# Will this change to a Trainium2 kernel pass its check?

The kernel runs 3 model parts in a row (tinystar, lstm, stablelm) on the 8 cores of one Trainium2 chip. It is written with Tile and Bass and kept as a source tree under src/, which a build step joins into one file. The check builds it, runs it in the instruction-level simulator with the race detector on, and compares the outputs with a reference. The source before the change passes.

## The change

~~~diff
--- a/src/duet.py
+++ b/src/duet.py
@@ -65,27 +65,28 @@
             steps.run(lanes, arena, c, ls, n, self.exchange, self.turn(5), pieces, sends)
             if n == 3:
                 norm.power(lanes, c, sl, self.exchange.cc.last_trigger)
-        with Section(lanes, "last_rows") as s:
+        with Section(lanes, "queries") as s:
             s.act.mark(lanes.nc.scalar.activation(c.spark[:], c.minus_half[:], Act.Exp))
             s.done(s.act, c.spark, c.minus_half)
+            self.stream.pump(s, len(self.stream.loads) - self.stream.sent)
             heads.spread(s, self.arena, self.c, self.sl)
-            self.stream.pump(s, len(self.stream.loads) - self.stream.sent)
-            self.project(3)(s)
+        self.decode()
         outputs.rows(self.exchange, ls, 3)
         outputs.store_tokens()
         outputs.store_rows()
-        self.decode()
         for half in range(2):
             self.exchange.gather(sl.mixall[half][:].rearrange("p r u b -> p r (u b)"), sl.mixt[half][:].rearrange("p u b -> p (u b)"))
         for half in range(2):
             output.run(lanes, arena, c, sl, half)
-        self.exchange.gather(sl.y2all[:], sl.y2[:])
+            rows = slice(half * 64, half * 64 + 64)
+            self.exchange.gather(sl.y2all[rows], sl.y2[rows])
     def decode(self):
         with Section(self.lanes, "decode") as s:
             d = attend.Decode(s, self.arena, self.c, self.sl)
             d.prepare()
             for g in range(4):
                 d.scores(g)
+            self.project(3)(s)
             for g in range(4):
                 d.rows(g)
                 d.top(g)
--- a/src/schedule.py
+++ b/src/schedule.py
@@ -14,7 +14,7 @@
 from src.tinystar import layers as tinystar
 from src.tinystar import load as tinystar_load
 from src.tinystar.plan import Plan as TinystarPlan
-SENDS = 2 + STEPS + STEPS + 1 + 1 + STEPS // 2 + 2 + 1
+SENDS = 2 + STEPS + STEPS + 1 + 1 + STEPS // 2 + 2 + 2
 def all_loads(ins, c, ts, ls, sl):
     first, second = tinystar_load.loads(ins, ts, 0), tinystar_load.loads(ins, ts, 1)
     halves = stablelm_load.cache(sl.keys, ins["stablelm_k_past"], 2)
@@ -49,5 +49,7 @@
                 stablelm_load.columns(s, arena, c, sl, 4)
         tinystar.run(lanes, arena, c, ts, stream, exchange, ins, between, before_last, keys)
         Duet(lanes, arena, c, ls, sl, keys, stream, exchange).run(ts.x, outputs)
-    nc.sync.dma_start(out=outs[2][:, :], in_=sl.y2all[:].rearrange("b r n -> b (r n)"))
+    for half in range(2):
+        rows = slice(half * 64, half * 64 + 64)
+        nc.sync.dma_start(out=outs[2][rows, :], in_=sl.y2all[rows].rearrange("b r n -> b (r n)"))
 
--- a/src/stablelm/plan.py
+++ b/src/stablelm/plan.py
@@ -36,7 +36,8 @@
         self.turned = late.take("sl_turned", [P, GROUPS, P], F32)
         self.back = late.take("sl_back", [P, GROUPS, P], BF16)
         self.weights = late.take("sl_weights", [P, GROUPS, P], BF16)
-        self.px = [late.take(f"sl_px{g}", [P, 2, 8, PER], BF16) for g in range(GROUPS)]
+        self.px = [late.take(f"sl_px{g}", [P, 2, 8, PER], BF16) for g in range(GROUPS - 1)]
+        self.px.append(arena.region("act", skip=43904).take("sl_px3", [P, 2, 8, PER], BF16))
         self.y2all = late.take("sl_y2all", [P, 8, OWN], BF16)
         self.ht = arena.region("act", skip=26112).take("sl_ht", [P, KT, P], BF16)
         late = arena.region("act", skip=26112)
~~~

## Review

The change moves project(3) into the decode section, splits the y2 gather in two and moves sl_px3 to act offset 43904. This read of src/duet.py is to find what run() orders around these points before the change.

~~~text
$ cat -n src/duet.py | sed -n '1,80p'
1	from src.common import norm
2	from src.common.order import Section
3	from src.common.types import Act
4	from src.lstm import cell, project, start, steps
5	from src.stablelm import attend, heads, load, output
6	class Duet:
7	    def __init__(self, lanes, arena, c, ls, sl, keys, stream, exchange):
8	        self.lanes, self.arena, self.c, self.ls, self.sl, self.stream, self.exchange = lanes, arena, c, ls, sl, stream, exchange
9	        self.keys = keys
10	        self.own = [lanes.dma(f"own{i}") for i in range(5)]
11	    def turn(self, n):
12	        return lambda s: self.keys.turn(s, n)
13	    def pump(self, n):
14	        return lambda s: self.stream.pump(s, n)
15	    def drive(self, i, quarters, step=(0, 1)):
16	        return lambda s: cell.drive(s, self.arena, self.c, self.ls, i, quarters, step)
17	    def second_drive(self, s):
18	        s.pe.wait(s.dve, s.dve.n)
19	        self.drive(0, range(4), (1,))(s)
20	    def by_step(self, n):
21	        return lambda s: s.give(("inputs", n // 2), s.dve, cell.by_step(s, s.dve, self.ls, n // 2, n % 2))
22	    def own_inputs(self, i):
23	        def piece(s):
24	            s.sp.wait(s.dve, s.dve.n)
25	            project.own_columns(s, self.c, self.ls, i, self.own[i])
26	        return piece
27	    def project(self, i):
28	        return lambda s: project.pair(s, self.arena, self.c, self.ls, i, 7)
29	    def first_rows(self, s):
30	        project.first_rows(s, self.arena, self.c, self.ls, 6)
31	    def statistics(self, s):
32	        heads.statistics(s, self.sl)
33	        load.own_input(s, self.c, self.sl, self.own[4])
34	    def turned(self, s):
35	        heads.turned(s, self.arena, self.c, self.sl)
36	    def qkv(self, part):
37	        return lambda s: heads.project(s, self.arena, self.c, self.sl, part)
38	    def rotate(self, s):
39	        heads.rotate(s, self.sl)
40	    def pieces(self):
41	        low, high = (0, 1), (2, 3)
42	        return (
43	            (self.pump(2), self.second_drive, self.own_inputs(0), self.by_step(2), self.by_step(3), self.drive(1, low), self.turn(3)),
44	            (self.pump(2), self.own_inputs(1), self.drive(1, high), self.turn(6)),
45	            (self.pump(2), self.project(0), self.first_rows, self.by_step(4), self.by_step(5), self.drive(2, low)),
46	            (self.pump(2), self.own_inputs(2), self.drive(2, high), self.statistics, self.turn(5)),
47	            (self.pump(2), self.by_step(6), self.by_step(7), self.drive(3, low), self.turned),
48	            (self.pump(2), self.own_inputs(3), self.drive(3, high), self.qkv(0), self.turn(3)),
49	            (self.pump(2), self.project(1), self.qkv(1)),
50	            (self.pump(2), self.project(2), self.qkv(2), self.rotate),
51	        )
52	    def sends(self):
53	        ls, sl, gather = self.ls, self.sl, self.exchange.gather
54	        inputs = lambda n: lambda: start.send_inputs(ls, self.exchange, n)
55	        rows = lambda i: lambda: self.outputs.rows(self.exchange, ls, i)
56	        tokens = lambda: self.outputs.tokens(self.exchange, ls)
57	        return ((inputs(4),), (inputs(5),), (lambda: gather(sl.x[:], ls.first[:]), inputs(6)), (inputs(7),), (rows(0),), (), (rows(1),),
58	                (rows(2), tokens))
59	    def run(self, x, outputs):
60	        self.outputs = outputs
61	        lanes, arena, c, ls, sl = self.lanes, self.arena, self.c, self.ls, self.sl
62	        start.turned(lanes, arena, c, ls, x, self.exchange)
63	        start.start_state(lanes, arena, c, ls)
64	        for n, (pieces, sends) in enumerate(zip(self.pieces(), self.sends())):
65	            steps.run(lanes, arena, c, ls, n, self.exchange, self.turn(5), pieces, sends)
66	            if n == 3:
67	                norm.power(lanes, c, sl, self.exchange.cc.last_trigger)
68	        with Section(lanes, "last_rows") as s:
69	            s.act.mark(lanes.nc.scalar.activation(c.spark[:], c.minus_half[:], Act.Exp))
70	            s.done(s.act, c.spark, c.minus_half)
71	            heads.spread(s, self.arena, self.c, self.sl)
72	            self.stream.pump(s, len(self.stream.loads) - self.stream.sent)
73	            self.project(3)(s)
74	        outputs.rows(self.exchange, ls, 3)
75	        outputs.store_tokens()
76	        outputs.store_rows()
77	        self.decode()
78	        for half in range(2):
79	            self.exchange.gather(sl.mixall[half][:].rearrange("p r u b -> p r (u b)"), sl.mixt[half][:].rearrange("p u b -> p (u b)"))
80	        for half in range(2):
~~~

The printed lines show project(3) before decode() inside section last_rows, and outputs.rows after it; the changed order keeps outputs.rows after project(3) but after decode. This read is to find project.pair, its PSUM bank and engine order.

~~~text
$ cat -n src/lstm/project.py | sed -n '1,80p'
1	import concourse.bass as bass
2	from src.common import moves
3	from src.common.types import P, Alu
4	from src.lstm.config import FT, KT, SEQS
5	def own_columns(s, c, p, i, lane):
6	    src = p.xs[i][:, :, bass.ds(c.pid % FT, 1), :].rearrange("p t f b -> p t (f b)")
7	    s.load(lane, p.xown[:, 2 * i:2 * i + 2, :], src, p.xown, p.xs[i])
8	def pair(s, arena, c, p, i, bank):
9	    nc = s.lanes.nc
10	    ps = arena.bank(bank)[:, 0:2 * SEQS]
11	    s.claim(s.pe, bank)
12	    for k in range(KT):
13	        last = nc.tensor.matmul(ps, lhsT=p.w_own[:, k, :], rhs=p.state[i][:, :, k, :], start=k == 0, stop=k == KT - 1)
14	    n = s.pe.mark(last)
15	    s.dve.wait(s.pe, n)
16	    n = s.dve.mark(nc.vector.scalar_tensor_tensor(p.yt[:].rearrange("p t b -> p (t b)"), ps, p.b_own[:, 0:1],
17	                                                  p.xown[:, 2 * i:2 * i + 2, :].rearrange("p t b -> p (t b)"), Alu.add, Alu.add))
18	    s.pe.wait(s.dve, n)
19	    ps = arena.bank16(bank)[0:SEQS, 0:2 * P]
20	    n = moves.turn(s, c, ps, [p.yt[:, t, :] for t in range(2)])
21	    s.give(bank, s.act, moves.copy_after(s, s.act, p.y1[i][:].rearrange("p t u -> p (t u)"), ps, (s.pe, n)))
22	    s.done(s.pe, p.w_own, p.state[i], p.yt, c.ident, arena.pairs[bank // 2])
23	    s.done(s.dve, p.yt, p.b_own, p.xown, arena.pairs[bank // 2])
24	    s.hand(s.act, p.y1[i])
25	    s.done(s.act, arena.pairs[bank // 2])
26	def first_rows(s, arena, c, p, bank):
27	    ps = arena.bank16(bank)[:, 0:P]
28	    s.claim(s.pe, bank)
29	    n = moves.turn(s, c, ps, [p.yt[:].rearrange("p t b -> p (t b)")[:, 0:P]])
30	    s.give(bank, s.dve, moves.copy_after(s, s.dve, p.first[:], ps, (s.pe, n)))
31	    s.done(s.pe, p.yt)
32	    s.hand(s.dve, p.first)
~~~

The lines of src/duet.py call decode() after last_rows, and the diff shows it creating attend.Decode. This read is to find which PSUM banks, engines and waits the decode uses around scores, rows and top.

~~~text
$ cat -n src/stablelm/attend.py | sed -n '1,80p'
1	from src.common import moves
2	from src.common.types import P, Act, Alu, Axis
3	from src.stablelm.config import CHUNK, E, GROUPS, HEADS, OWN, PER, SCALE
4	from src.stablelm.heads import regroup
5	class Decode:
6	    def __init__(self, s, arena, c, p):
7	        self.s, self.nc, self.arena, self.c, self.p = s, s.lanes.nc, arena, c, p
8	        self.scored, self.turned, self.weighed, self.spreads, self.mixed, self.taken = ({} for _ in range(6))
9	    def prepare(self):
10	        s, p = self.s, self.p
11	        for px in p.px:
12	            s.dve.mark(self.nc.vector.memset(px[:], 0.0))
13	        s.done(s.dve, *p.px)
14	    def scores(self, g):
15	        s, nc, p = self.s, self.nc, self.p
16	        ps = self.arena.bank(g)
17	        for keys in p.keys[2 * g:2 * g + 2]:
18	            s.claim(s.pe, ("turned", keys.name))
19	        for b in range(g * PER, (g + 1) * PER):
20	            keys = p.keys[b // CHUNK]
21	            for pair in range(2):
22	                at = (2 * (b % PER) + pair) * 8
23	                last = nc.tensor.matmul(ps[:, at:at + 8], lhsT=keys[:, b % CHUNK, pair * P:(pair + 1) * P], rhs=p.qx[:, :, b],
24	                                        start=at == 0, stop=at == 504, skip_group_check=True)
25	        self.scored[g] = s.pe.mark(last)
26	        s.done(s.pe, p.qx, self.arena.pairs[g // 2], *p.keys[2 * g:2 * g + 2])
27	    def rows(self, g):
28	        s, nc, p = self.s, self.nc, self.p
29	        src = self.arena.bank(g).rearrange("p (b r h s) -> p h r s b", r=2, h=HEADS, s=2)
30	        out = p.quarters[:, g, :].rearrange("p (r s b) -> p r s b", r=2, s=2)
31	        for h, lane in enumerate((s.act, s.dve, s.act, s.dve)):
32	            rows = slice(h * PER, (h + 1) * PER)
33	            moves.copy_after(s, lane, out[rows], src[rows, h], (s.pe, self.scored[g]))
34	            s.done(lane, p.quarters, self.arena.pairs[g // 2])
35	        s.dve.wait(s.act, s.act.n)
36	        s.dve.wait_self()
37	        s.dve.mark(nc.vector.transpose(p.turned[:, g, :], p.quarters[:, g, :]))
38	    def top(self, g):
39	        s, nc, p = self.s, self.nc, self.p
40	        base = p.stat[:, 1, g:g + 1]
41	        s.dve.wait_self()
42	        s.dve.mark(nc.vector.reduce_max(base, p.turned[:, g, :], axis=Axis.X))
43	        s.dve.wait_self()
44	        self.turned[g] = s.dve.mark(nc.vector.tensor_scalar(base, base, p.stat[:, 0, g:g + 1], -SCALE, Alu.max, Alu.mult))
45	    def weigh(self, g):
46	        s, nc, p = self.s, self.nc, self.p
47	        col = lambda i: p.stat[:, i, g:g + 1]
48	        s.act.wait(s.dve, self.turned[g])
49	        s.act.mark(nc.scalar.activation(p.weights[:, g, :], p.turned[:, g, :], Act.Exp, bias=col(1), scale=SCALE, accum_out=col(3)))
50	        self.weighed[g] = s.act.mark(nc.scalar.activation(col(2), col(0), Act.Exp, bias=col(1), scale=SCALE))
51	    def spread(self, g):
52	        s, nc, p = self.s, self.nc, self.p
53	        col = lambda i: p.stat[:, i, g:g + 1]
54	        s.dve.wait(s.act, self.weighed[g])
55	        s.dve.mark(nc.vector.tensor_tensor(col(4), col(3), col(2), Alu.add))
56	        s.dve.wait_self()
57	        s.dve.mark(nc.vector.reciprocal(col(4), col(4)))
58	        s.dve.wait_self()
59	        s.dve.mark(nc.vector.tensor_scalar(p.weights[:, g, :], p.weights[:, g, :], col(4), None, Alu.mult))
60	        s.dve.mark(nc.vector.tensor_tensor(col(5), col(2), col(4), Alu.mult))
61	        s.dve.wait_self()
62	        s.dve.mark(nc.vector.transpose(p.back[:, g, :], p.weights[:, g, :]))
63	        s.dve.wait_self()
64	        src = p.back[:, g, :].rearrange("p (r s b) -> p r s b", r=2, s=2)
65	        out = p.px[g][:].rearrange("p r (h s) b -> p h r s b", s=2)
66	        for h in range(HEADS):
67	            lane = s.dve if h == 1 else s.act
68	            rows = slice(h * PER, (h + 1) * PER)
69	            if h == 0:
70	                lane.wait(s.dve, s.dve.n)
71	            self.spreads.setdefault(g, {})[lane] = moves.copy(s, lane, out[rows, h], src[rows])
72	        s.done(s.act, p.turned, p.stat, p.weights, p.back, p.px[g])
73	        s.done(s.dve, p.turned, p.stat, p.weights, p.back, p.px[g])
74	    def mix(self, g):
75	        s, nc, p = self.s, self.nc, self.p
76	        s.claim(s.pe, 4 + g)
77	        for lane, n in self.spreads[g].items():
78	            s.pe.wait(lane, n)
79	        ps = self.arena.bank(4 + g)[:, 0:8 * PER]
80	        for b in range(g * PER, (g + 1) * PER):
~~~

The change moves sl_px3 to region act with skip 43904. This read of src/stablelm/plan.py is to find the regions, offsets and neighbours of the px tiles and y2all.

~~~text
$ cat -n src/stablelm/plan.py | sed -n '1,80p'
1	from src.common.types import BF16, F32, P
2	from src.stablelm.config import BATCH, CHUNK, GROUPS, HALF, HEADS, KT, OWN, PER, ROT, RUN
3	KB = 1024
4	VALUES = (("ring", 18 * KB), ("ring", 27 * KB), ("ring", 36 * KB), ("ring", 45 * KB), ("raw", 0), ("ring", 0), ("ring", 54 * KB), ("raw", 8 * KB))
5	class Plan:
6	    def __init__(self, arena):
7	        const = arena.region("const", skip=14 * KB + 512)
8	        self.rows = const.take("sl_rows", [2 * KT, P], BF16)
9	        self.vec = const.take("sl_vec", [P, 2 * KT], F32)
10	        self.bias = const.take("sl_bias", [1, 3 * OWN], BF16)
11	        self.cs16 = const.take("sl_cs16", [P, 4, ROT], BF16)
12	        self.cs = const.take("sl_cs", [P, 4, ROT], F32)
13	        self.stack = const.take("sl_stack", [P, OWN // HEADS], BF16)
14	        self.place = const.take("sl_place", [P, PER], F32)
15	        self.quarter = const.take("sl_quarter", [P, GROUPS], F32)
16	        self.w = [arena.region("ring", skip=skip * KB).take(f"sl_w{n}", [P, KT, OWN], BF16) for n, skip in (("q", 0), ("k", 9), ("v", 54))]
17	        self.w_o = arena.region("ring", skip=9 * KB).take("sl_w_o", [P, KT, OWN], BF16)
18	        keys = arena.region("keys")
19	        self.keys = [keys.take(f"sl_k{i}", [P, CHUNK, RUN], BF16) for i in range(BATCH // CHUNK)]
20	        self.values = [arena.region(name, skip=skip).take(f"sl_v{i}", [P, CHUNK, RUN], BF16) for i, (name, skip) in enumerate(VALUES)]
21	        early = arena.region("act")
22	        self.x = early.take("sl_x", [P, 8, P], BF16)
23	        self.xown = early.take("sl_xown", [P, OWN], BF16)
24	        self.st = early.take("sl_st", [P, 2, 6], F32)
25	        self.mv = early.take("sl_mv", [P, 2], F32)
26	        self.rstd = early.take("sl_rstd", [P, 1], F32)
27	        self.stat = early.take("sl_stat", [P, 8, GROUPS], F32)
28	        early = arena.region("act", skip=3 * KB)
29	        self.qkv = early.take("sl_qkv", [P, 3 * OWN], F32)
30	        self.rot = early.take("sl_rot", [P, 2, 8 * 2 * ROT], F32)
31	        self.qd = early.take("sl_qd", [P, HEADS, P], BF16)
32	        self.qx = early.take("sl_qx", [P, 8, BATCH], BF16)
33	        self.xn = arena.region("act", skip=43904).take("sl_xn", [P, HALF], BF16)
34	        late = arena.region("act", skip=12 * KB)
35	        self.quarters = late.take("sl_quarters", [P, GROUPS, P], F32)
36	        self.turned = late.take("sl_turned", [P, GROUPS, P], F32)
37	        self.back = late.take("sl_back", [P, GROUPS, P], BF16)
38	        self.weights = late.take("sl_weights", [P, GROUPS, P], BF16)
39	        self.px = [late.take(f"sl_px{g}", [P, 2, 8, PER], BF16) for g in range(GROUPS)]
40	        self.y2all = late.take("sl_y2all", [P, 8, OWN], BF16)
41	        self.ht = arena.region("act", skip=26112).take("sl_ht", [P, KT, P], BF16)
42	        late = arena.region("act", skip=26112)
43	        self.m1 = late.take("sl_m1", [P, HEADS, P], BF16)
44	        self.mix32 = late.take("sl_mix32", [P, OWN], F32)
45	        self.mixb = late.take("sl_mixb", [P, OWN], BF16)
46	        self.mixt = [late.take(f"sl_mixt{i}", [P, 2, P // 2], BF16) for i in range(2)]
47	        self.y2 = late.take("sl_y2", [P, OWN], BF16)
48	        self.conv = late.take("sl_conv", [P, 2, P], F32)
49	        self.mixall = [late.take(f"sl_mixall{i}", [P, 8, 2, P // 2], BF16) for i in range(2)]
~~~

The lines of plan.py show sl_xn at act offset 43904, the place that the changed sl_px3 takes, and sl_mixall ending the late region. This read is to find what the rest of attend.py does with px, stat and the section closings.

~~~text
$ cat -n src/stablelm/attend.py | sed -n '74,140p'
74	    def mix(self, g):
75	        s, nc, p = self.s, self.nc, self.p
76	        s.claim(s.pe, 4 + g)
77	        for lane, n in self.spreads[g].items():
78	            s.pe.wait(lane, n)
79	        ps = self.arena.bank(4 + g)[:, 0:8 * PER]
80	        for b in range(g * PER, (g + 1) * PER):
81	            values, at = p.values[b // CHUNK], b % PER * 8
82	            s.arrived(s.pe, values)
83	            for pair in range(2):
84	                last = nc.tensor.matmul(ps[:, at:at + 8], lhsT=values[:, b % CHUNK, pair * P:(pair + 1) * P], rhs=p.px[g][:, pair, :, b % PER],
85	                                        start=at == 0 and pair == 0, stop=b % PER == PER - 1 and pair == 1, skip_group_check=True)
86	        self.mixed[g] = s.pe.mark(last)
87	        s.done(s.pe, p.px[g], self.arena.pairs[2 + g // 2], *p.values[2 * g:2 * g + 2])
88	    def take(self, g):
89	        s, p = self.s, self.p
90	        src = self.arena.bank(4 + g)[:, 0:8 * PER].rearrange("p (b h s) -> p s h b", h=HEADS, s=2)
91	        counts = []
92	        for t, lane in enumerate((s.act, s.dve)):
93	            rows = slice(t * E, (t + 1) * E)
94	            counts.append((lane, moves.copy_after(s, lane, p.m1[rows, :, g * PER:(g + 1) * PER], src[rows, t], (s.pe, self.mixed[g]))))
95	            s.done(lane, p.m1, self.arena.pairs[2 + g // 2])
96	        self.taken[g] = counts
97	    def new_weights(self, half):
98	        rows = slice(half * 64, half * 64 + 64)
99	        self.s.dve.wait_self()
100	        self.regrouped = regroup(self.s, self.p, self.arena.bank(2 + half), self.p.stat[:, 5, :], self.p.stat[:, 6, :], half, rows)
101	    def finish(self, half):
102	        s, nc, p = self.s, self.nc, self.p
103	        rows = slice(half * 64, half * 64 + 64)
104	        for lane, n in (*self.taken[2 * half], *self.taken[2 * half + 1]):
105	            s.pe.wait(lane, n)
106	        ps = self.arena.bank(half)[rows, 0:OWN]
107	        for h in range(HEADS):
108	            last = nc.tensor.matmul(ps[:, h * E:(h + 1) * E], lhsT=p.m1[:, h, rows], rhs=p.stack[:], start=h == 0, stop=h == 3, skip_group_check=True)
109	        n = s.pe.mark(last)
110	        heads = lambda t: t.rearrange("p (h e) -> p h e", e=E)
111	        new = heads(p.qkv[rows, 2 * OWN:])
112	        s.dve.wait_self()
113	        s.dve.mark(nc.vector.tensor_tensor(heads(p.mix32[rows, :]), new, p.stat[rows, 6, :].unsqueeze(2).to_broadcast([64, HEADS, E]), Alu.mult))
114	        s.dve.wait_self()
115	        s.dve.wait(s.pe, n)
116	        n = s.dve.mark(nc.vector.tensor_tensor(p.mixb[rows, :], p.mix32[rows, :], ps, Alu.add))
117	        s.pe.wait(s.dve, n)
118	        out = self.arena.bank16(2 + half)[:, 0:P]
119	        n = moves.turn(s, self.c, out, [p.mixb[rows, u * P:(u + 1) * P] for u in range(2)], rows)
120	        moves.copy_after(s, s.dve, p.mixt[half][:].rearrange("p u b -> p (u b)"), out, (s.pe, n))
121	        s.done(s.pe, p.m1, p.stack, p.mixb, self.c.ident, *self.arena.pairs[0:2])
122	        s.hand(s.dve, p.mixt[half])
123	        s.done(s.dve, p.mix32, p.mixb, p.stat, p.qkv, *self.arena.pairs[0:2])
~~~

The Decode lines show px zeroed in prepare and read in mix. This look is to find every region call with its skip, so that the tenants of act near offset 43904 can be compared.

~~~text
$ grep -rnE 'region\(|def take|late\.take|early\.take' src
src/tinystar/start.py:29:    gap = arena.region("act", skip=36 * 1024).take("gap", [P, 2 * P], F32)
src/tinystar/plan.py:6:        act = arena.region("act")
src/tinystar/plan.py:10:        act = arena.region("act", skip=12 * 1024)
src/tinystar/plan.py:31:        const = arena.region("const", skip=2048)
src/tinystar/plan.py:33:        late = arena.region("act", skip=43904)
src/tinystar/plan.py:35:        self.maskt = late.take("ts_maskt", [P, 2, P], BF16)
src/tinystar/plan.py:40:        ring = arena.region("ring")
src/common/arena.py:15:    def take(self, name, shape, dtype):
src/common/arena.py:31:    def region(self, name, skip=0):
src/common/stream.py:23:    def take(self):
src/common/consts.py:7:        region = arena.region("const")
src/common/consts.py:12:        scratch = arena.region("ring")
src/lstm/plan.py:5:        early = arena.region("act", skip=3072)
src/lstm/plan.py:6:        self.xt = [early.take(f"ls_xt{n}", [P, 8, FT * PER], BF16) for n in range(STEPS)]
src/lstm/plan.py:7:        act = arena.region("act", skip=12 * 1024)
src/lstm/plan.py:19:        self.y0 = arena.region("act", skip=46080).take("y0", [P, FT * P], BF16)
src/lstm/plan.py:20:        const = arena.region("const", skip=11 * 1024)
src/lstm/plan.py:24:        raw = arena.region("raw")
src/lstm/plan.py:27:        self.h0 = [arena.region("ring", skip=(8 + 9 * i) * 1024).take(f"ls_h0{i}", [SEQS, HID // 2], BF16) for i in range(2)]
src/lstm/plan.py:28:        late = arena.region("ring", skip=62 * 1024)
src/lstm/plan.py:29:        self.c0 = late.take("ls_c0", [SEQS, P], BF16)
src/lstm/plan.py:30:        self.b_row = late.take("ls_b_row", [1, P], BF16)
src/lstm/plan.py:31:        self.first = late.take("ls_first", [P, P], BF16)
src/stablelm/plan.py:7:        const = arena.region("const", skip=14 * KB + 512)
src/stablelm/plan.py:16:        self.w = [arena.region("ring", skip=skip * KB).take(f"sl_w{n}", [P, KT, OWN], BF16) for n, skip in (("q", 0), ("k", 9), ("v", 54))]
src/stablelm/plan.py:17:        self.w_o = arena.region("ring", skip=9 * KB).take("sl_w_o", [P, KT, OWN], BF16)
src/stablelm/plan.py:18:        keys = arena.region("keys")
src/stablelm/plan.py:20:        self.values = [arena.region(name, skip=skip).take(f"sl_v{i}", [P, CHUNK, RUN], BF16) for i, (name, skip) in enumerate(VALUES)]
src/stablelm/plan.py:21:        early = arena.region("act")
src/stablelm/plan.py:22:        self.x = early.take("sl_x", [P, 8, P], BF16)
src/stablelm/plan.py:23:        self.xown = early.take("sl_xown", [P, OWN], BF16)
src/stablelm/plan.py:24:        self.st = early.take("sl_st", [P, 2, 6], F32)
src/stablelm/plan.py:25:        self.mv = early.take("sl_mv", [P, 2], F32)
src/stablelm/plan.py:26:        self.rstd = early.take("sl_rstd", [P, 1], F32)
src/stablelm/plan.py:27:        self.stat = early.take("sl_stat", [P, 8, GROUPS], F32)
src/stablelm/plan.py:28:        early = arena.region("act", skip=3 * KB)
src/stablelm/plan.py:29:        self.qkv = early.take("sl_qkv", [P, 3 * OWN], F32)
src/stablelm/plan.py:30:        self.rot = early.take("sl_rot", [P, 2, 8 * 2 * ROT], F32)
src/stablelm/plan.py:31:        self.qd = early.take("sl_qd", [P, HEADS, P], BF16)
src/stablelm/plan.py:32:        self.qx = early.take("sl_qx", [P, 8, BATCH], BF16)
(58 lines in all)
~~~

The plan lines use GROUPS, HALF, PER, OWN and P in the shapes. This look is to find their values, so that sizes can be computed.

~~~text
$ grep -rnE '^[A-Z0-9_, ]+ = ' src
src/main.py:2:EIGHT = ("core_a", "core_b", "hbm")
src/tinystar/config.py:1:LAYERS = 2
src/tinystar/config.py:2:TOKENS, D, HEADS, E, FFN = 1024, 768, 12, 64, 3072
src/tinystar/config.py:3:KT = D // 128
src/tinystar/config.py:4:EPS = 1e-5
src/tinystar/config.py:5:SCALE = 0.125
src/tinystar/config.py:6:NEG = -1e30
src/tinystar/config.py:7:JT = 8
src/tinystar/config.py:8:HALF = D // 2
src/tinystar/config.py:9:GROUPS, PER = 3, 4
src/tinystar/config.py:10:ROWS = 32
src/tinystar/config.py:11:G_A, B_A, G_M, B_M, B_UP, B_Q, B_KV = 0, 6, 12, 18, 24, 48, 60
src/tinystar/config.py:12:VECTORS = 61
src/tinystar/ffn.py:7:UP_BANKS = (4, 5, 0, 1, 4, 5)
src/tinystar/attend.py:6:PASS = (3, 1, 2, 0)
src/schedule.py:17:SENDS = 2 + STEPS + STEPS + 1 + 1 + STEPS // 2 + 2 + 1
src/common/arena.py:2:KB = 1024
src/common/arena.py:3:SIZES = {F32: 4, BF16: 2, U8: 1}
src/common/arena.py:4:REGIONS = {
src/common/arena.py:11:END = 160 * KB + 47616
src/common/stream.py:1:RING = 10
src/common/types.py:2:F32, BF16, U8 = mybir.dt.float32, mybir.dt.bfloat16, mybir.dt.uint8
src/common/types.py:4:CORES = 8
src/common/types.py:5:P = 128
src/common/types.py:6:GROUPS = [list(range(CORES))]
src/lstm/config.py:1:STEPS, SEQS, HID = 8, 96, 1024
src/lstm/config.py:2:KT = HID // 128
src/lstm/config.py:3:FT = 6
src/lstm/config.py:4:FIRST_I, PER = 32, 12
src/lstm/config.py:5:GATES = (0, 1, 3, 2)
src/lstm/config.py:6:IN, FORGET, OUT, CELL = range(4)
src/lstm/config.py:7:PITCH = 256
src/lstm/config.py:8:EARLY = 4
src/build.py:13:SRC = Path(__file__).resolve().parent
src/build.py:14:NAME = (SRC / "NAME").read_text().strip()
src/build.py:15:FUNCS = (ast.FunctionDef, ast.AsyncFunctionDef, ast.Lambda)
src/build.py:16:COMPS = (ast.ListComp, ast.SetComp, ast.DictComp, ast.GeneratorExp)
src/build.py:155:LOADED = {}
src/stablelm/config.py:1:BATCH, D, HEADS, E, PAST = 128, 2048, 4, 64, 128
src/stablelm/config.py:2:HALF = D // 2
(52 lines in all)
~~~

The region list names lstm/plan.py tiles in act, notably y0 at 46080; the plan lines printed before it put sl_xn at 43904. This read is to find those tiles' sizes and where yt, xown, y1 and state sit.

~~~text
$ cat -n src/lstm/plan.py | sed -n '1,50p'
1	from src.common.types import BF16, F32, P
2	from src.lstm.config import FT, HID, KT, PER, SEQS, STEPS
3	class Plan:
4	    def __init__(self, arena):
5	        early = arena.region("act", skip=3072)
6	        self.xt = [early.take(f"ls_xt{n}", [P, 8, FT * PER], BF16) for n in range(STEPS)]
7	        act = arena.region("act", skip=12 * 1024)
8	        self.state = [act.take(f"ls_state{i}", [P, 2, KT, SEQS], BF16) for i in range(4)]
9	        self.h0t = act.take("ls_h0t", [P, KT, SEQS], BF16)
10	        self.xs = [act.take(f"ls_xs{i}", [P, 2, FT, SEQS], BF16) for i in range(4)]
11	        self.xown = act.take("ls_xown", [P, STEPS, SEQS], BF16)
12	        self.send = [act.take(f"ls_send{i}", [P, SEQS], BF16) for i in range(2)]
13	        self.cell = [act.take(f"ls_cell{i}", [P, SEQS], F32) for i in range(2)]
14	        self.gate = act.take("ls_gate", [P, 4, SEQS], F32)
15	        self.prod = act.take("ls_prod", [P, 2, SEQS], F32)
16	        self.xsend = act.take("ls_xsend", [P, STEPS, FT, PER], BF16)
17	        self.yt = act.take("ls_yt", [P, 2, SEQS], BF16)
18	        self.y1 = [act.take(f"ls_y1{i}", [SEQS, 2, P], BF16) for i in range(4)]
19	        self.y0 = arena.region("act", skip=46080).take("y0", [P, FT * P], BF16)
20	        const = arena.region("const", skip=11 * 1024)
21	        self.w_own = const.take("ls_w_own", [P, KT, P], BF16)
22	        self.b_in = const.take("ls_b_in", [1, 4 * P], BF16)
23	        self.b_own = const.take("ls_b_own", [P, 1], F32)
24	        raw = arena.region("raw")
25	        self.w_in = raw.take("ls_w_in", [P, KT, 4 * P], BF16)
26	        self.w_back = raw.take("ls_w_back", [P, KT, 4 * P], BF16)
27	        self.h0 = [arena.region("ring", skip=(8 + 9 * i) * 1024).take(f"ls_h0{i}", [SEQS, HID // 2], BF16) for i in range(2)]
28	        late = arena.region("ring", skip=62 * 1024)
29	        self.c0 = late.take("ls_c0", [SEQS, P], BF16)
30	        self.b_row = late.take("ls_b_row", [1, P], BF16)
31	        self.first = late.take("ls_first", [P, P], BF16)
~~~

The constants list stopped short of the later stablelm values. This read of src/stablelm/config.py is to find GROUPS, PER, OWN, CHUNK, RUN and KT.

~~~text
$ cat -n src/stablelm/config.py | sed -n '1,20p'
1	BATCH, D, HEADS, E, PAST = 128, 2048, 4, 64, 128
2	HALF = D // 2
3	KT = D // 128
4	OWN = HEADS * E
5	RUN = 4 * E
6	GROUPS, PER = 4, 32
7	CHUNK = 16
8	ROT = 8
9	EPS = 1e-6
10	SCALE = 0.125
~~~

From the printed sizes, old sl_px3 spanned act bytes 21504 to 22528, the start of ls_state3; the new one starts at 43904, where ls_y13 ends. The decode and last_rows code uses s.claim, give, hand, done and arrived without showing their meaning. This read of src/common/order.py is to find what each guards.

~~~text
$ cat -n src/common/order.py | sed -n '1,80p'
1	class Lane:
2	    def __init__(self, engine, sem):
3	        self.engine, self.sem, self.n, self.seen = engine, sem, 0, {}
4	    def mark(self, inst, by=1):
5	        inst.then_inc(self.sem, by)
6	        self.n += by
7	        return self.n
8	    def wait(self, other, n):
9	        if n > self.seen.get(other, 0):
10	            self.engine.wait_ge(other.sem, n)
11	            self.seen[other] = n
12	    def wait_self(self):
13	        self.wait(self, self.n)
14	class Lanes:
15	    def __init__(self, tc):
16	        nc = tc.nc
17	        self.tc, self.nc = tc, nc
18	        self.pe = Lane(nc.tensor, tc.alloc_semaphore("lane_pe"))
19	        self.act = Lane(nc.scalar, tc.alloc_semaphore("lane_act"))
20	        self.dve = Lane(nc.vector, tc.alloc_semaphore("lane_dve"))
21	        self.pool = Lane(nc.gpsimd, tc.alloc_semaphore("lane_pool"))
22	        self.sp = Lane(nc.sync, None)
23	        self.dmas = []
24	    def dma(self, name):
25	        lane = Lane(None, self.tc.alloc_semaphore(name))
26	        self.dmas.append(lane)
27	        return lane
28	class Section:
29	    def __init__(self, lanes, name):
30	        self.lanes, self.name, self.keys, self.credits, self.arrivals = lanes, name, {}, {}, {}
31	        self.ends, self.hands = {}, []
32	        self.pe, self.act, self.dve, self.pool, self.sp = lanes.pe, lanes.act, lanes.dve, lanes.pool, lanes.sp
33	    def _all(self):
34	        return [self.pe, self.act, self.dve, self.pool, self.sp, *self.lanes.dmas]
35	    def __enter__(self):
36	        for lane in self._all():
37	            lane.n, lane.seen = 0, {}
38	        self.guard = self.lanes.tc.tile_critical(name=self.name, done=self.keys)
39	        self.guard.__enter__()
40	        return self
41	    def done(self, lane, *tensors):
42	        self.ends.setdefault(lane, {}).update((t.name, t) for t in tensors)
43	    def hand(self, lane, *tensors, skip=0):
44	        self.hands.append((lane, lane.n + skip, tensors))
45	    def give(self, what, lane, n=None):
46	        self.credits.setdefault(what, []).append((lane, lane.n if n is None else n))
47	    def claim(self, lane, *what):
48	        for one in what:
49	            for other, n in self.credits.pop(one, ()):
50	                lane.wait(other, n)
51	    def arrived(self, lane, tensor):
52	        for dma, n in self.arrivals.get(tensor.name, ()):
53	            lane.wait(dma, n)
54	    def load(self, lane, out, in_, *tensors, engine=None, run=None):
55	        cap = {"max_dma_last_dim": run} if run else {}
56	        n = lane.mark((engine or self.lanes.nc.sync).dma_start(out=out, in_=in_, **cap), 16)
57	        if tensors:
58	            self.done(lane, *tensors)
59	        return n
60	    def __exit__(self, *args):
61	        if args[0] is None:
62	            for lane, n, tensors in self.hands:
63	                self.keys.setdefault((lane.sem, min(n, lane.n)), []).extend(t[:] for t in tensors)
64	            for lane in self._all():
65	                if lane.n:
66	                    self.keys.setdefault((lane.sem, lane.n), []).extend(t[:] for t in self.ends.get(lane, {}).values())
67	        return self.guard.__exit__(*args)
~~~

The diff splits the last gather of y2 by half after each output.run. Which rows of y2 does output.run write for each half, on which banks, and which guards does it set?

~~~text
$ cat -n src/stablelm/output.py | sed -n '1,60p'
1	from src.common.order import Section
2	from src.common.types import P, Alu
3	from src.common.warm import warm
4	from src.stablelm.config import KT, OWN
5	WARM = 8
6	def run(lanes, arena, c, p, half):
7	    nc = lanes.nc
8	    rows = slice(half * 64, half * 64 + 64)
9	    with Section(lanes, f"output{half}") as s:
10	        ps = arena.bank(4 + half)[rows, 0:OWN]
11	        for k in range(KT):
12	            last = nc.tensor.matmul(ps, lhsT=p.mixall[half][:, k // 2, k % 2, :], rhs=p.w_o[:, k, :], start=k == 0, stop=k == KT - 1)
13	        n = s.pe.mark(last)
14	        s.dve.wait(s.pe, n)
15	        s.dve.mark(nc.vector.tensor_tensor(p.y2[rows, :], p.xown[rows, :], ps, Alu.add))
16	        if half == 0:
17	            warm(s, arena, 6, c.ident[:], p.w_o[:, 0:2, :], WARM)
18	            s.done(s.pe, c.ident)
19	        s.done(s.pe, p.w_o, p.mixall[half], arena.pairs[2])
20	        s.done(s.dve, p.y2, p.xown, arena.pairs[2])
~~~

output.run writes 64 y2 rows per half. Which gather calls exist, for the SENDS count, and does one already send fewer than 128 rows?

~~~text
$ grep -rnE 'gather\(|send_inputs|SENDS|exchange\.cc' src
src/duet.py:54:        inputs = lambda n: lambda: start.send_inputs(ls, self.exchange, n)
src/duet.py:57:        return ((inputs(4),), (inputs(5),), (lambda: gather(sl.x[:], ls.first[:]), inputs(6)), (inputs(7),), (rows(0),), (), (rows(1),),
src/duet.py:67:                norm.power(lanes, c, sl, self.exchange.cc.last_trigger)
src/duet.py:79:            self.exchange.gather(sl.mixall[half][:].rearrange("p r u b -> p r (u b)"), sl.mixt[half][:].rearrange("p u b -> p (u b)"))
src/duet.py:82:        self.exchange.gather(sl.y2all[:], sl.y2[:])
src/outputs.py:12:        exchange.gather(self.y0[:, :, :], ls.y0[:])
src/outputs.py:14:        exchange.gather(self.y1[i][:, :, :], ls.y1[i][:].rearrange("b t u -> b (t u)"))
src/tinystar/layers.py:7:        exchange.gather(p.kvall[l][:], p.kv[:])
src/schedule.py:17:SENDS = 2 + STEPS + STEPS + 1 + 1 + STEPS // 2 + 2 + 1
src/schedule.py:43:    with Exchange(tc, SENDS, buffers) as exchange:
src/common/exchange.py:13:    def gather(self, every, mine, pattern="R p f -> S p R f", hold=False):
src/lstm/start.py:24:        send_inputs(p, exchange, n, hold=n == 1)
src/lstm/start.py:25:def send_inputs(p, exchange, n, hold=False):
src/lstm/start.py:26:    exchange.gather(p.xt[n][:], p.xsend[:, n].rearrange("p f b -> p (f b)"), hold=hold)
src/lstm/steps.py:23:    exchange.gather(p.state[i][:, t], p.send[t][:])
~~~

The last lines list the gather calls; ls.y1 already sends 96 rows, SEQS in lstm/config.py, and no listed send starts at row 64, so that row offset stays unproven. The read lines settle state3 against px3, bank 7, and y2all against m1. What does the check print?

## Verdict

1. project(3) moves into decode, after the px memsets. By the sizes in lstm/plan.py, ls_state3 spans act 12288+3*3072=21504 to 24576. Old sl_px3 began at 21504, so its memset could have overwritten part of the state. New sl_px3 spans 43904 to 44928, after ls_y13 (ends 43904) and before y0 (46080). sl_px2 ends at 21504, so these tiles stay apart.
2. Bank 7: project.pair waits PE to DVE and back (project.py 15 to 18), and gives the bank on ACT (line 21); mix(3) claims it (attend.py 76).
3. New y2all spans 21504 to 25600, clear of sl_m1 at 26112. A peer's first y2 half needs this core's mixt0; its copy on DVE follows the DVE wait for project(3)'s matmuls on PE. The remote write therefore cannot overtake the read of ls_state3.
4. ls_y13 is handed at its ACT count, and outputs.rows follows decode. mixall ends at 34816, below ls_xown at 35328.
5. One more gather matches the SENDS increase by one. output.run writes y2 rows by half. A 64-row send starting at row 64 was not proven legal, and the wait between send 0 and output1 on shared y2 was not fully read; both remain open, likely harmless.

Forecast: passes.

## The check

~~~text
tile_stack_tinystar_lstm_stablelm.py: 35 modules, 1530 lines
Relative error of output 0 in the simulator: 4.693e-03
Relative error of output 1 in the simulator: 4.977e-03
Relative error of output 2 in the simulator: 6.113e-03
1 passed
~~~

## What the pass rests on

The check printed 1 passed, with errors of 4.693e-03, 4.977e-03 and 6.113e-03. The choice likely to matter most is sl_px3 at 43904, away from ls_state3. This look searches the libraries for the conflicting-read message and the race detector's error.

~~~text
$ grep -rnE 'potentially conflicting|RaceCondition|uninitialized' lib/concourse
(library or docs, not printed)
~~~

The decode body after the change holds both accesses, on different engines: in what order do prepare, scores, project(3), rows, mix and finish now stand in src/duet.py?

~~~text
$ cat -n src/duet.py | sed -n '66,110p'
66	            if n == 3:
67	                norm.power(lanes, c, sl, self.exchange.cc.last_trigger)
68	        with Section(lanes, "queries") as s:
69	            s.act.mark(lanes.nc.scalar.activation(c.spark[:], c.minus_half[:], Act.Exp))
70	            s.done(s.act, c.spark, c.minus_half)
71	            self.stream.pump(s, len(self.stream.loads) - self.stream.sent)
72	            heads.spread(s, self.arena, self.c, self.sl)
73	        self.decode()
74	        outputs.rows(self.exchange, ls, 3)
75	        outputs.store_tokens()
76	        outputs.store_rows()
77	        for half in range(2):
78	            self.exchange.gather(sl.mixall[half][:].rearrange("p r u b -> p r (u b)"), sl.mixt[half][:].rearrange("p u b -> p (u b)"))
79	        for half in range(2):
80	            output.run(lanes, arena, c, sl, half)
81	            rows = slice(half * 64, half * 64 + 64)
82	            self.exchange.gather(sl.y2all[rows], sl.y2[rows])
83	    def decode(self):
84	        with Section(self.lanes, "decode") as s:
85	            d = attend.Decode(s, self.arena, self.c, self.sl)
86	            d.prepare()
87	            for g in range(4):
88	                d.scores(g)
89	            self.project(3)(s)
90	            for g in range(4):
91	                d.rows(g)
92	                d.top(g)
93	                d.weigh(g)
94	                if g:
95	                    d.spread(g - 1)
96	            d.spread(3)
97	            for g in range(3):
98	                d.mix(g)
99	            d.new_weights(0)
100	            d.new_weights(1)
101	            d.take(0)
102	            d.take(1)
103	            d.finish(0)
104	            d.mix(3)
105	            d.take(2)
106	            d.take(3)
107	            d.finish(1)
~~~

The decode lines show prepare first and project(3) after the scores, not which check raises first. With sl_px3 alone back at act 21504, does a bad read, a race or something else end the run?

The new offset 43904 keeps sl_px3 off the first 1024 bytes of ls_state3. prepare zeroes sl_px3 on DVE at the start of the decode body, and project(3) reads ls_state3 on PE later in that body, where Tile adds no order between aliases. At 21504 the zeros would cover part of the final state before project(3) reads it, after the four score groups. The read should find bytes last written through sl_px3, or else the race detector should name the unordered DVE write and PE read.

~~~diff
--- a/src/stablelm/plan.py
+++ b/src/stablelm/plan.py
@@ -37,7 +37,7 @@
         self.back = late.take("sl_back", [P, GROUPS, P], BF16)
         self.weights = late.take("sl_weights", [P, GROUPS, P], BF16)
         self.px = [late.take(f"sl_px{g}", [P, 2, 8, PER], BF16) for g in range(GROUPS - 1)]
-        self.px.append(arena.region("act", skip=43904).take("sl_px3", [P, 2, 8, PER], BF16))
+        self.px.append(arena.region("act", skip=21504).take("sl_px3", [P, 2, 8, PER], BF16))
         self.y2all = late.take("sl_y2all", [P, 8, OWN], BF16)
         self.ht = arena.region("act", skip=26112).take("sl_ht", [P, KT, P], BF16)
         late = arena.region("act", skip=26112)
~~~

A bad read is likely: a PE matmul of project(3) reads ls_state3 and the message should say potentially conflicting with sl_px3, likely on several workers. A data race between the DVE memset and that matmul is the second possibility.

~~~text
tile_stack_tinystar_lstm_stablelm.py: 35 modules, 1530 lines
E   concourse.bass_interp.WorkerRaceCondition: Worker process crashed during simulation: 5 (exit code 1)
E   Worker 5 raised bass_rust.RaceCondition: Single-core race (core 4)
E   WRITE(timed_kernel/sl_px3_225) without proper synchronization with prior op READ(timed_kernel/ls_state3_149) which is PE instruction #1956, but this WRITE is only synchronized with PE instructions through #1699.
E   Prior Instruction I-3597 :  PE Matmult wait:S[DMAHOSTGEN1_88]>=96 out=[dt.float32@banks67_set+512:[[1024, 128], [1, 192]]] in=[dt.bfloat16@timed_kernel/ls_state3_149_set:[[1536, 128], [768, 2], [1, 96]], dt.bfloat16@timed_kernel/ls_w_own_169_set:[[1024, 128], [1, 128]]] start_tensor_calc=True stop_tensor_calc=False tile_size=(128, 128) tile_position=(0, 0)  layer=timed_kernel
E   Current Instruction I-3340 : DVE Memset wait:S[DMAHOSTGEN1_88]>=96 out=[dt.uint32@timed_kernel/sl_px3_225_set:[[256, 128], [1, 256]]] mode=Const constant=0  update:S[lane_dve]++1 layer=timed_kernel
E   Prior READ AP: PhysicalAccessPattern(ap=[[1536, 128], [768, 2], [1, 96]], offset=0, dtype=dt.bfloat16, dynamic_ap_info=None, memref='timed_kernel/ls_state3_149', memsetref='timed_kernel/ls_state3_149_set', shape_register=None, bass_ap=None)
E   Current WRITE AP: PhysicalAccessPattern(ap=[[256, 128], [1, 256]], offset=0, dtype=dt.uint32, dynamic_ap_info=None, memref='timed_kernel/sl_px3_225', memsetref='timed_kernel/sl_px3_225_set', shape_register=None, bass_ap=None)
E   Shadow view of prior READ:2303
E   Shadow view of current WRITE:2304
E   Prior Instruction Traceback:
E     File "test_sim_stack_tinystar_lstm_stablelm.py", line 1161, in test_tile_stack_tinystar_lstm_stablelm
E       _rtest()
E     File "test_sim_stack_tinystar_lstm_stablelm.py", line 867, in test_tile_stack_tinystar_lstm_stablelm
E       _ret = tile_stack_tinystar_lstm_stablelm_kernel(tc, ins, outs)
E     File "src/main.py:9, in tile_stack_tinystar_lstm_stablelm_kernel
E       schedule__run(tc, ins, outs)
E     File "src/schedule.py:51, in schedule__run
E       duet__Duet(lanes, arena, c, ls, sl, keys, stream, exchange).run(ts.x, outputs)
E     File "src/duet.py:73, in run
E       self.decode()
E     File "src/duet.py:89, in decode
E       self.project(3)(s)
E     File "src/duet.py:28, in <lambda>
E       return lambda s: lstm_project__pair(s, self.arena, self.c, self.ls, i, 7)
E     File "src/lstm/project.py:13, in lstm_project__pair
E       last = nc.tensor.matmul(ps, lhsT=p.w_own[:, k, :], rhs=p.state[i][:, :, k, :], start=k == 0, stop=k == lstm_config__KT - 1)
E   Current Instruction Traceback:
E     File "test_sim_stack_tinystar_lstm_stablelm.py", line 1161, in test_tile_stack_tinystar_lstm_stablelm
E       _rtest()
E     File "test_sim_stack_tinystar_lstm_stablelm.py", line 867, in test_tile_stack_tinystar_lstm_stablelm
E       _ret = tile_stack_tinystar_lstm_stablelm_kernel(tc, ins, outs)
E     File "src/main.py:9, in tile_stack_tinystar_lstm_stablelm_kernel
E       schedule__run(tc, ins, outs)
E     File "src/schedule.py:51, in schedule__run
E       duet__Duet(lanes, arena, c, ls, sl, keys, stream, exchange).run(ts.x, outputs)
E     File "src/duet.py:73, in run
E       self.decode()
E     File "src/duet.py:86, in decode
E       d.prepare()
E     File "src/stablelm/attend.py:12, in prepare
E       s.dve.mark(self.nc.vector.memset(px[:], 0.0))
E   caused by RuntimeError: in instruction I-3340: OpDebugInfo(OpDebugInfoData { op_name: None, tensorizer_id: None, filename: Some("tile_stack_tinystar_lstm_stablelm.py"), lineno: Some(539), bass_funcname: Some("stablelm_attend__Decode.prepare"), kernel_name: Some("test_tile_stack_tinystar_lstm_stablelm:timed_kernel"), 
1 failed
~~~

## Why

In src/stablelm/plan.py, sl_px3 at act offset 43904 keeps off the bytes of ls_state3, which start at 21504, and the check passed. Decode.prepare zeroes sl_px3 on DVE; project(3) reads ls_state3 on PE later in the same body, with no wait of PE on DVE between them. With only that offset back at 21504, worker 5 raised RaceCondition: the memset was synchronized with PE only through #1699, the matmul's read was #1956. The runs do not isolate bank 7, the halved y2 gathers, the new place of sl_y2all or the earlier pump.

The try put a bad read first, expecting the zeros before the read; the message names the read as the prior access.

Here sl_px3 and ls_state3 held on shared bytes with project(3) in the section before decode, held on separate bytes within one body, and raced on shared bytes within one body.

Read before the verdict: src/duet.py:1-80, src/lstm/project.py:1-80, src/stablelm/attend.py:1-80, src/stablelm/plan.py:1-80, src/stablelm/attend.py:74-140, src/lstm/plan.py:1-50, src/stablelm/config.py:1-20, src/common/order.py:1-80, src/stablelm/output.py:1-60.
